# Will this change to a Trainium2 kernel pass its check?

The kernel runs 3 model parts in a row (sdxl, openelm, qwen317) on the 8 cores of one Trainium2 chip. It is written with Tile and Bass and kept as a source tree under src/, which a build step joins into one file. The check builds it, runs it in the instruction-level simulator with the race detector on, and compares the outputs with a reference. The source before the change passes.

## The change

~~~diff
--- a/src/common/consts.py
+++ b/src/common/consts.py
@@ -9,8 +9,8 @@
     for j, half, par, q, jj in np.ndindex(2, 2, 2, 16, 2):
         out[64 * j + 32 * half + 16 * par + q, par, jj, 32 * (2 * j + jj) + 16 * half + q] = 1
     return out.reshape(P, 4 * P)
-def copy(k, out, in_):
-    return lambda: k.nc.sync.dma_start(out=out, in_=in_)
+def copy(k, out, in_, engine=None):
+    return lambda: (engine or k.nc.sync).dma_start(out=out, in_=in_)
 def early(k):
     nc = k.nc
     k.ident, k.minus_half, k.zeros, k.ones = (k.tile(n) for n in ("ident", "minus_half", "zeros", "ones"))
--- a/src/openelm/load.py
+++ b/src/openelm/load.py
@@ -12,8 +12,8 @@
 def mask_inputs(k):
     own, keys = token_tables()
     own, keys = k.nc.inline_tensor(own, name="o_own_tokens"), k.nc.inline_tensor(keys, name="o_key_tokens")
-    own = copy(k, k.tile("o_qtok")[:], own[bass.ds(k.pid, 1), :].rearrange("a p -> p a"))
-    return [own, copy(k, k.tile("o_ktok")[:], keys[0, :].partition_broadcast(P))]
+    own = copy(k, k.tile("o_qtok")[:], own[bass.ds(k.pool_pid, 1), :].rearrange("a p -> p a"), k.nc.gpsimd)
+    return [own, copy(k, k.tile("o_ktok")[:], keys[0, :].partition_broadcast(P), k.nc.gpsimd)]
 def mask(k):
     nc, qtok, ktok, out = k.nc, k.tile("o_qtok"), k.tile("o_ktok"), k.tile("o_mask")
     nc.vector.tensor_scalar(out=out[:], in0=ktok[:], scalar1=qtok[:], scalar2=cfg.MASKED, op0=ALU.is_gt, op1=ALU.mult)
@@ -21,10 +21,10 @@
     ins, raw, g, out = k.ins, k.tile("o_cs_in"), k.tile("o_g_in"), []
     for n, name in enumerate(("openelm_cos", "openelm_sin")):
         for half in range(2):
-            src = ins[name][bass.ds(k.pid * 16 + 128 * half, 16), :]
-            out.append(copy(k, raw[16 * half : 16 * half + 16, 32 * n : 32 * n + 32], src))
+            src = ins[name][bass.ds(k.pool_pid * 16 + 128 * half, 16), :]
+            out.append(copy(k, raw[16 * half : 16 * half + 16, 32 * n : 32 * n + 32], src, k.nc.gpsimd))
     for n, name in enumerate(("openelm_g_qn", "openelm_g_kn")):
-        out.append(copy(k, g[:, n, :], ins[name][:].partition_broadcast(P)))
+        out.append(copy(k, g[:, n, :], ins[name][:].partition_broadcast(P), k.nc.gpsimd))
     return out
 def rope(k):
     nc, raw, cs, g, out = k.nc, k.tile("o_cs_in"), k.tile("o_cs32"), k.tile("o_g_in"), k.tile("o_rope")
@@ -46,7 +46,7 @@
         row = k.tile(f"o_row_{name}")
         for j in range(4):
             src = k.ins[f"openelm_{name}"][j * cfg.PIECE : (j + 1) * cfg.PIECE]
-            out.append(copy(k, row[32 * j : 32 * j + 32, :], src.partition_broadcast(32)))
+            out.append(copy(k, row[32 * j : 32 * j + 32, :], src.partition_broadcast(32), k.nc.gpsimd))
     return out
 def halves(k):
     nc = k.nc
--- a/src/qwen317/plan.py
+++ b/src/qwen317/plan.py
@@ -1,6 +1,6 @@
 from src.common.core import BF16, F32
 from src.sdxl.plan import region
-START = {"gate": ["o_attn"] * 6, "up": ["o_attn"] + ["o_ffn0"] * 5}
+START = {"gate": ["o_attn"] * 4 + ["o_ffn0"] * 2, "up": ["o_ffn0"] * 3 + ["q_in"] * 3}
 REGIONS = [
     region("q_weigh", [2, 128], F32, "start", "q_in"),
     *[region(f"q_w{n}{j}", [3 if j < 5 else 1, 768], BF16, START[n][j], "q_ffn") for n in ("gate", "up") for j in range(6)],
--- a/src/schedule.py
+++ b/src/schedule.py
@@ -20,8 +20,7 @@
 from src.sdxl.plan import REGIONS
 LOADS = [
     "s_wk", "s_wv", "s_wq", "s_mem", "s_wckv", *[f"s_wo{g}" for g in range(4)],
-    *[f"s_w{n}{j}{c}" for n in ("cq", "co") for j in range(2) for c in range(2)],
-    *[f"s_w{n}{j}" for n in ("gate", "up", "down") for j in range(2)],
+    *[f"s_wcq{j}{c}" for j in range(2) for c in range(2)], *[f"s_w{n}{j}" for n in ("co", "gate", "up") for j in range(2)], "s_wdown",
     "o_wq0", "o_wq1", "o_wkv", "o_wo0", "o_wo1", *[f"o_w{n}{c}" for n in ("gate", "up", "down") for c in range(2)],
     *[f"q_w{n}{j}" for n in ("gate", "up") for j in range(6)], "q_wdown0", "q_wdown1",
 ]
@@ -33,14 +32,15 @@
     k.stream.gate(k.arrived)
     k.stream.pump()
 def sdxl(k):
-    k.pid = k.nc.sync.partition_id()
+    k.pid, k.pool_pid = k.nc.sync.partition_id(), k.nc.gpsimd.partition_id()
     load.x_tiles(k)
     load.columns(k)
     consts.early(k)
     qkv.prepare(k)
     k.exchange.open(["s_kv_peer", "s_mix_all", "s_ckv_all"])
     o_load.halves(k)
-    small = vectors.load(k) + load.own_rows(k) + consts.late(k) + o_load.rope_inputs(k) + o_load.mask_inputs(k) + o_load.gains(k) + q_load.row_weights(k)
+    small = vectors.load(k) + load.own_rows(k) + consts.late(k) + q_load.row_weights(k)
+    k.later = o_load.rope_inputs(k) + o_load.mask_inputs(k) + o_load.gains(k)
     k.nc.gpsimd.tensor_copy(k.tile("s_cols32")[:], k.tile("s_cols")[:])
     k.stream.pump(until="s_wq")
     k.stream.small = small
--- a/src/sdxl/ffn.py
+++ b/src/sdxl/ffn.py
@@ -32,7 +32,7 @@
     hid, part = k.tile(f"s_hid{par}"), k.tile(f"s_part{par}")
     for half in range(2):
         lhs = lambda mt, rows: hid[:, mt, half * P : (half + 1) * P]
-        rhs = lambda c, mt, rows: k.tile(f"s_wdown{c // 2}")[:, mt, c % 2 * 320 : c % 2 * 320 + 320]
+        rhs = lambda c, mt, rows: k.tile("s_wdown")[:, mt, c * 320 : (c + 1) * 320]
         yield from mlp.down(k, banks, [part[:, j, half, :] for j in range(4)], lhs, rhs, [P] * cfg.HT, cfg.QUARTER)
 def send_parts(k, par):
     part = k.tile(f"s_part{par}")
--- a/src/sdxl/load.py
+++ b/src/sdxl/load.py
@@ -30,12 +30,11 @@
         out[f"s_wo{g}"] = cut(lambda t: t[:, :, 0:2, :], tiled(src[0:256, :]), 2) + cut(lambda t: t[0:64, :, 2, :], src[256:320, :], 2)
     for j in range(2):
         rows = slice(j * cfg.SPLIT, (j + 1) * cfg.SPLIT)
-        for name in ("cq", "co"):
-            for c, (part, src) in enumerate(cut(whole, tiled(w(name)[rows, :]), 2)):
-                out[f"s_w{name}{j}{c}"] = [(whole, src)]
+        for c, (part, src) in enumerate(cut(whole, tiled(w("cq")[rows, :]), 2)):
+            out[f"s_wcq{j}{c}"] = [(whole, src)]
+        out[f"s_wco{j}"] = [(whole, tiled(w("co")[rows, :]))]
         for name in ("gate", "up"):
             out[f"s_w{name}{j}"] = [(whole, tiled(w(name)[rows, :]))]
-    for c in range(2):
-        out[f"s_wdown{c}"] = [(whole, tiled(w("down")[:, c * cfg.SPLIT : (c + 1) * cfg.SPLIT]))]
+    out["s_wdown"] = [(whole, tiled(w("down")))]
     return out
 
--- a/src/sdxl/oproj.py
+++ b/src/sdxl/oproj.py
@@ -38,7 +38,7 @@
     mT = k.tile("s_mixcT")
     steps = [(j, m) for j in range(2) for m in range(5)]
     out = rows_bank(k)
-    weight = lambda n, j: k.tile(f"s_wco{n[0]}{j}")[:, n[1], :]
+    weight = lambda n, j: k.tile(f"s_wco{n[0]}")[:, n[1], j * cfg.SPLIT : (j + 1) * cfg.SPLIT]
     project(k, out, steps, lambda n: mT[:, n[1], 64 * n[0] : 64 * n[0] + 64], weight, cfg.SPLIT, bias="sdxl_b_co")
     k.nc.vector.tensor_add(pair(k.tile("s_x2")[:]), out, pair(k.tile("s_x1")[:]))
 
--- a/src/sdxl/plan.py
+++ b/src/sdxl/plan.py
@@ -26,9 +26,9 @@
     region("s_wckv", [2, 16, 160], BF16, "start", "s_ckv"),
     *[region(f"s_wo{g}", [2, 3, 640], BF16, "s_attn", "s_oproj") for g in range(4)],
     *[region(f"s_wcq{j}{c}", [5, 640], BF16, "s_ckv", "s_cq") for j in range(2) for c in range(2)],
-    *[region(f"s_wco{j}{c}", [5, 640], BF16, "s_oproj", "s_co") for j in range(2) for c in range(2)],
+    *[region(f"s_wco{j}", [5, 1280], BF16, "s_oproj", "s_co") for j in range(2)],
     *[region(f"s_w{n}{j}", [5, 640], BF16, "s_oproj", "o_wo") for n in ("gate", "up") for j in range(2)],
-    *[region(f"s_wdown{c}", [5, 640], BF16, "s_cq", "o_wo") for c in range(2)],
+    region("s_wdown", [5, 1280], BF16, "s_cq", "o_wo"),
 ]
 WORK = [
     *[region(f"s_xt{t}", [1280], BF16, "start", "s_ln1") for t in range(2)],
--- a/src/sdxl/selfattn.py
+++ b/src/sdxl/selfattn.py
@@ -39,6 +39,8 @@
 def attend(k):
     ckv.prepare(k)
     vectors.turn(k)
+    for load in k.later:
+        load()
     outs = [k.bank("acc", [P, 5, 65]) for _ in range(2)]
     for n in range(len(PAIRS) + 2):
         if n < len(PAIRS):
~~~

## Review

The diff merges the s_wco and s_wdown entries of LOADS, moves small loads from k.stream.small into k.later, and sets k.pool_pid in src/schedule.py. This look follows that hunk: in which order do the sdxl phases run, and where are the stream and the memory imported?

~~~text
$ cat -n src/schedule.py | sed -n '1,80p'
1	from src.common import consts, vectors
2	from src.common.arena import Arena
3	from src.common.core import Core
4	from src.common.exchange import Exchange
5	from src.common.mlp import run
6	from src.common.order import Filler, warm
7	from src.common.stages import AT
8	from src.common.stream import Stream
9	from src.openelm import attn as o_attn
10	from src.openelm import ffn as o_ffn
11	from src.openelm import inputs as o_inputs
12	from src.openelm import load as o_load
13	from src.openelm import plan as o_plan
14	from src.openelm import qkv as o_qkv
15	from src.qwen317 import ffn as q_ffn
16	from src.qwen317 import inputs as q_inputs
17	from src.qwen317 import load as q_load
18	from src.qwen317 import plan as q_plan
19	from src.sdxl import ckv, crossattn, ffn, ln1, load, oproj, qkv, selfattn
20	from src.sdxl.plan import REGIONS
21	LOADS = [
22	    "s_wk", "s_wv", "s_wq", "s_mem", "s_wckv", *[f"s_wo{g}" for g in range(4)],
23	    *[f"s_w{n}{j}{c}" for n in ("cq", "co") for j in range(2) for c in range(2)],
24	    *[f"s_w{n}{j}" for n in ("gate", "up", "down") for j in range(2)],
25	    "o_wq0", "o_wq1", "o_wkv", "o_wo0", "o_wo1", *[f"o_w{n}{c}" for n in ("gate", "up", "down") for c in range(2)],
26	    *[f"q_w{n}{j}" for n in ("gate", "up") for j in range(6)], "q_wdown0", "q_wdown1",
27	]
28	LAST = ["s_y_all0", "o_y_all0", "o_y_all1", "q_y_all"]
29	def at(k, stage):
30	    k.arena.now = AT[stage]
31	    k.stream.pump()
32	def resume(k):
33	    k.stream.gate(k.arrived)
34	    k.stream.pump()
35	def sdxl(k):
36	    k.pid = k.nc.sync.partition_id()
37	    load.x_tiles(k)
38	    load.columns(k)
39	    consts.early(k)
40	    qkv.prepare(k)
41	    k.exchange.open(["s_kv_peer", "s_mix_all", "s_ckv_all"])
42	    o_load.halves(k)
43	    small = vectors.load(k) + load.own_rows(k) + consts.late(k) + o_load.rope_inputs(k) + o_load.mask_inputs(k) + o_load.gains(k) + q_load.row_weights(k)
44	    k.nc.gpsimd.tensor_copy(k.tile("s_cols32")[:], k.tile("s_cols")[:])
45	    k.stream.pump(until="s_wq")
46	    k.stream.small = small
47	    k.arena.set_banks(tr=(0, 1, 6, 7), warm=(5,))
48	    at(k, "s_ln1")
49	    k.stream.flush()
50	    warm(k, 16)
51	    ln1.run(k)
52	    at(k, "s_qkv")
53	    k.arena.set_banks(tr=(0, 1), mm=(2, 3, 4, 5), acc=(6, 7), stat=(7,), row=(2, 4), warm=(6,))
54	    qkv.run(k)
55	    k.arena.now = AT["s_attn"]
56	    selfattn.attend(k)
57	    resume(k)
58	    k.arena.now = AT["s_ckv"]
59	    ckv.project(k)
60	    x1 = oproj.begin(k)
61	    o_load.rope(k)
62	    o_load.mask(k)
63	    warm(k, 5)
64	    k.arena.now = AT["s_oproj"]
65	    oproj.self_out(k, x1)
66	    resume(k)
67	    k.exchange.open(["s_h3T_all1", "s_h3T_all0", "s_part_all1"])
68	    at(k, "s_cq")
69	    ffn.prepare(k)
70	    crossattn.queries(k)
71	    at(k, "s_cattn")
72	    crossattn.attend(k)
73	    at(k, "s_co")
74	    oproj.cross_out(k)
75	    at(k, "s_ln3")
76	    ffn.norm_and_gather(k)
77	    k.arena.now = AT["s_ffn1"]
78	    k.arena.set_banks(tr=(0, 1), mm=(4, 5, 2, 3), wide=(6,), stat=(7,), warm=(7,))
79	    y1 = ffn.begin(k, 1, "wide")
80	    warm(k, 12)
~~~

src/schedule.py showed the sdxl phases up to s_ffn1 (lines 35-80), k.stream.pump at stages, k.stream.gate(k.arrived) in resume, and the imports of Arena and Stream from src/common (lines 2 and 8). This look follows k.stream.pump and k.stream.small of the diff: when does the stream issue each load, on which queue, and what bounds it?

~~~text
$ cat -n src/common/stream.py | sed -n '1,70p'
1	from src.common.order import after
2	class Stream:
3	    def __init__(self, k, loads, depth=4):
4	        self.k, self.todo, self.count, self.gates, self.small = k, list(loads), 0, [], []
5	        self.sems = [k.tc.alloc_semaphore(f"stream{n}") for n in range(depth)]
6	    def gate(self, inst):
7	        self.gates = [inst.ins]
8	    def start(self, engine=None, small=3):
9	        k, (name, parts) = self.k, self.todo.pop(0)
10	        tile, sem = k.tile(name), self.sems[self.count % len(self.sems)]
11	        self.count += 1
12	        with k.tc.tile_critical(name=f"load_{name}", done={(sem, 16 * len(parts)): [tile]}) as section:
13	            for part, src in parts:
14	                (engine or k.nc.sync).dma_start(out=part(tile), in_=src).then_inc(sem, 16)
15	        for inst in self.gates:
16	            after(k.tc, section, inst, "the stream pauses for an exchange")
17	        for _ in range(min(small, len(self.small))):
18	            self.small.pop(0)()
19	    def flush(self):
20	        while self.small:
21	            self.small.pop(0)()
22	    def pump(self, until=None):
23	        k = self.k
24	        while self.todo and k.arena.regions[self.todo[0][0]].first <= k.arena.now:
25	            name = self.todo[0][0]
26	            self.start()
27	            if name == until:
28	                break
~~~

The imports at lines 2 and 8 of src/schedule.py name the Arena and the Stream, and k.arena.now is set there per stage. This look follows k.arena: how does a tile get its offset, and what happens when a region is not yet free?

~~~text
$ cat -n src/common/arena.py | sed -n '1,80p'
1	from concourse import mybir
2	from src.common.stages import ORDER
3	SBUF_BYTES = 191 * 1024
4	BANKS = 8
5	BANK_BYTES = 2048
6	SIZES = {mybir.dt.float32: 4, mybir.dt.bfloat16: 2}
7	class Region:
8	    def __init__(self, name, shape, dtype, first, last, offset=None):
9	        self.name, self.shape, self.dtype, self.first, self.last, self.offset = name, shape, dtype, first, last, offset
10	        size = SIZES[dtype]
11	        for n in shape[1:]:
12	            size *= n
13	        self.bytes = -(-size // 32) * 32
14	    def meets(self, other):
15	        return self.first <= other.last and other.first <= self.last
16	def pack(regions, capacity=SBUF_BYTES):
17	    placed = [r for r in regions if r.offset is not None]
18	    for r in sorted(regions, key=lambda r: (r.first - r.last - 1) * r.bytes):
19	        if r.offset is not None:
20	            continue
21	        busy = sorted((o.offset, o.offset + o.bytes) for o in placed if o.meets(r))
22	        at = 0
23	        for lo, hi in busy:
24	            if at + r.bytes <= lo:
25	                break
26	            at = max(at, hi)
27	        assert at + r.bytes <= capacity, f"no room for {r.name} ({r.bytes} bytes, stages {r.first} to {r.last}) at {at}"
28	        r.offset = at
29	        placed.append(r)
30	    return {r.name: r for r in regions}
31	class Arena:
32	    def __init__(self, sbuf, psum, regions):
33	        self.sbuf, self.psum, self.regions, self.now, self.serial = sbuf, psum, pack(regions), 0, 0
34	        self.banks, self.turn = {}, {}
35	    def check(self, name):
36	        r = self.regions[name]
37	        assert r.first <= self.now <= r.last, f"{name} is planned for {ORDER[r.first]} to {ORDER[r.last]}, not {ORDER[self.now]}"
38	    def tile(self, name):
39	        r = self.regions[name]
40	        return self.sbuf.tile(list(r.shape), r.dtype, name=name, offset=r.offset)
41	    def set_banks(self, **groups):
42	        self.banks, self.turn = groups, dict.fromkeys(groups, 0)
43	    def bank(self, group, shape, dtype=mybir.dt.float32):
44	        choice = self.banks[group]
45	        first = choice[self.turn[group] % len(choice)]
46	        self.turn[group] += 1
47	        self.serial += 1
48	        return self.psum.tile(list(shape), dtype, name=f"{group}_{self.serial}", offset=first * BANK_BYTES)
~~~

src/common/arena.py lines 16-30 place regions by first fit between stages and assert a fit; src/common/stream.py lines 22-28 hold the queue behind its head. Open hazards: fit, starved loads, semaphore reuse, late small loads. This look follows START: which later stages pump the stream in src/schedule.py?

~~~text
$ cat -n src/schedule.py | sed -n '77,156p'
77	    k.arena.now = AT["s_ffn1"]
78	    k.arena.set_banks(tr=(0, 1), mm=(4, 5, 2, 3), wide=(6,), stat=(7,), warm=(7,))
79	    y1 = ffn.begin(k, 1, "wide")
80	    warm(k, 12)
81	    run(ffn.hidden(k, 1, "mm"))
82	    resume(k)
83	    run(ffn.down(k, 1, "mm"))
84	    ffn.send_parts(k, 1)
85	    at(k, "s_red1")
86	    k.arena.set_banks(tr=(0, 1), mm=(2, 3, 6), bg=(4, 5), wide=(6, 3), acc=(7,), stat=(7,), warm=(7,))
87	    k.filler.add(ffn.background(k, 0, "bg"))
88	    k.filler.take(4)
89	    ffn.reduce(k, 1, y1)
90	    k.stream.gate(k.arrived)
91	def openelm(k):
92	    k.exchange.open(["o_kvT_all", "o_h2T_all"])
93	    at(k, "o_in")
94	    k.nc.gpsimd.memset(k.tile("o_V")[:, :, :, 64:65], 1.0)
95	    o_inputs.run(k)
96	    at(k, "o_qkv")
97	    o_qkv.run(k)
98	    at(k, "o_kv")
99	    o_qkv.share_kv(k)
100	    k.arena.now = AT["o_attn"]
101	    k.exchange.zero(["s_y_all1"])
102	    o_attn.attend(k)
103	    resume(k)
104	    at(k, "o_wo")
105	    o_attn.project(k)
106	    k.filler.drain()
107	    warm(k, 10)
108	    k.arena.now = AT["o_ffn0"]
109	    k.exchange.open(["o_part_all0", "o_part_all1", "q_hT_all", "s_part_all0", "s_y_all1"])
110	    ffn.send_parts(k, 0)
111	    ffn.send_out(k, 1)
112	    k.exchange.zero(LAST)
113	    run(o_ffn.work(k, 0, "mm"))
114	    resume(k)
115	    k.filler.add(o_ffn.work(k, 1, "bg"))
116	    k.filler.take(6)
117	    at(k, "o_red0")
118	    o_ffn.total(k, 0, "wide")
119	    k.stream.gate(k.arrived)
120	    at(k, "q_in")
121	    q_inputs.run(k)
122	    q_inputs.residual(k)
123	    ffn.reduce(k, 0, ffn.begin(k, 0, "wide"))
124	    k.filler.drain()
125	    k.exchange.open(["q_part_all", *LAST])
126	def qwen(k):
127	    k.arena.now = AT["q_ffn"]
128	    k.arena.set_banks(tr=(0, 1), mm=(2, 3, 6, 7), bg=(4, 5), wide=(0, 1))
129	    q_ffn.run(k, lambda: (ffn.send_out(k, 0), k.exchange.to_first("o_y_all0", k.tile("o_y0")[:])))
130	    o_ffn.total(k, 1, "bg")
131	    k.exchange.to_first("o_y_all1", k.tile("o_y1")[:])
132	    for par in (1, 0):
133	        ffn.store(k, par)
134	    o_ffn.store(k, 0)
135	    at(k, "q_out")
136	    q_ffn.finish(k)
137	    q_ffn.store(k)
138	    o_ffn.store(k, 1)
139	def run_all(tc, ins, outs):
140	    k = Core(tc, ins, outs)
141	    with tc.sbuf_pool(name="arena", bufs=1) as sbuf, tc.psum_pool(name="banks", bufs=1) as psum, tc.manual_schedule():
142	        k.arena = Arena(sbuf, psum, REGIONS + o_plan.REGIONS + q_plan.REGIONS)
143	        loads = {**load.weights(k), **o_load.weights(k), **q_load.weights(k)}
144	        k.stream = Stream(k, [(name, loads[name]) for name in LOADS])
145	        k.exchange, k.filler = Exchange(k), Filler()
146	        sdxl(k)
147	        openelm(k)
148	        qwen(k)
149	        k.exchange.close()
~~~

src/schedule.py lines 108-125 showed pumps inside resume at line 114 and at lines 117 and 120, so the o_ffn0 and q_in loads have a pump. The diff moves the loads of o_qtok, o_ktok, o_cs_in, o_g_in and o_row_* and changes other regions; this look asks for the size and stages of each region in src/.

~~~text
$ grep -rnE 'region\(|^ORDER|^AT|START|^def region|Region\(' src
src/sdxl/plan.py:4:def region(name, shape, dtype, first, last):
src/sdxl/plan.py:5:    return Region(name, [P, *shape], dtype, AT[first], AT[last])
src/sdxl/plan.py:7:    region("ident", [128], BF16, "start", "end"),
src/sdxl/plan.py:8:    region("zeros", [512], BF16, "start", "end"),
src/sdxl/plan.py:9:    region("minus_half", [1], F32, "start", "end"),
src/sdxl/plan.py:10:    region("ones", [128], BF16, "start", "q_in"),
src/sdxl/plan.py:11:    region("regroup", [64], BF16, "start", "s_oproj"),
src/sdxl/plan.py:12:    region("vector_rows", [128], BF16, "start", "s_ckv"),
src/sdxl/plan.py:13:    region("vectors", [66], F32, "s_attn", "q_in"),
src/sdxl/plan.py:14:    region("bias_rows", [3, 1280], BF16, "start", "q_in"),
src/sdxl/plan.py:15:    region("group_sums", [2, 128], F32, "start", "end"),
src/sdxl/plan.py:16:    region("spread", [4, 128], F32, "start", "q_in"),
src/sdxl/plan.py:19:    region("s_cols", [2, 10], BF16, "start", "s_qkv"),
src/sdxl/plan.py:20:    region("s_cols32", [2, 10], F32, "start", "s_qkv"),
src/sdxl/plan.py:21:    region("s_xown", [1280], BF16, "start", "s_oproj"),
src/sdxl/plan.py:24:    *[region(f"s_w{n}", [10, 320], BF16, "start", "s_qkv") for n in "qkv"],
src/sdxl/plan.py:25:    region("s_mem", [2048], BF16, "start", "s_ckv"),
src/sdxl/plan.py:26:    region("s_wckv", [2, 16, 160], BF16, "start", "s_ckv"),
src/sdxl/plan.py:27:    *[region(f"s_wo{g}", [2, 3, 640], BF16, "s_attn", "s_oproj") for g in range(4)],
src/sdxl/plan.py:28:    *[region(f"s_wcq{j}{c}", [5, 640], BF16, "s_ckv", "s_cq") for j in range(2) for c in range(2)],
src/sdxl/plan.py:29:    *[region(f"s_wco{j}{c}", [5, 640], BF16, "s_oproj", "s_co") for j in range(2) for c in range(2)],
src/sdxl/plan.py:30:    *[region(f"s_w{n}{j}", [5, 640], BF16, "s_oproj", "o_wo") for n in ("gate", "up") for j in range(2)],
src/sdxl/plan.py:31:    *[region(f"s_wdown{c}", [5, 640], BF16, "s_cq", "o_wo") for c in range(2)],
src/sdxl/plan.py:34:    *[region(f"s_xt{t}", [1280], BF16, "start", "s_ln1") for t in range(2)],
src/sdxl/plan.py:35:    *[region(f"s_xn{t}", [1280], BF16, "s_ln1", "s_ln1") for t in range(2)],
src/sdxl/plan.py:36:    *[region(f"s_ln1_small{t}", [32], F32, "s_ln1", "s_ln1") for t in range(2)],
src/sdxl/plan.py:37:    region("s_hT", [10, 256], BF16, "s_ln1", "s_qkv"),
src/sdxl/plan.py:38:    region("s_QT", [3, 256], BF16, "s_qkv", "s_attn"),
src/sdxl/plan.py:39:    region("s_kv", [1418], BF16, "start", "s_attn"),
src/sdxl/plan.py:40:    region("s_kv_peer", [1418], BF16, "start", "s_attn"),
src/sdxl/plan.py:41:    *[region(f"s_P{n}", [512], BF16, "s_attn", "s_attn") for n in range(4)],
src/sdxl/plan.py:42:    *[region(f"s_PT{n}", [4, 128], BF16, "s_attn", "s_attn") for n in range(4)],
src/sdxl/plan.py:43:    region("s_nmax", [10], F32, "s_attn", "s_attn"),
src/sdxl/plan.py:44:    region("s_rec", [10], F32, "s_attn", "s_attn"),
src/sdxl/plan.py:45:    region("s_mix", [2, 320], BF16, "s_attn", "s_oproj"),
src/sdxl/plan.py:46:    region("s_mix_all", [8, 320], BF16, "start", "s_oproj"),
src/sdxl/plan.py:47:    region("s_mixO", [3, 256], BF16, "s_oproj", "s_oproj"),
src/sdxl/plan.py:48:    region("s_memT", [16, 128], BF16, "s_attn", "s_ckv"),
src/sdxl/plan.py:49:    region("s_ckv", [2, 160], BF16, "s_ckv", "s_cq"),
src/sdxl/plan.py:50:    region("s_ckv_all", [8, 2, 160], BF16, "start", "s_cattn"),
(138 lines in all)
~~~

Forty of 138 lines came, up to src/sdxl/plan.py line 50; they place s_wco at s_oproj to s_co and s_wdown at s_cq to o_wo, but not the o_ tiles. In src/openelm: which stages hold o_qtok, o_ktok, o_cs_in, o_g_in and o_row_*, and who uses them?

~~~text
$ grep -rnE 'region\(|o_row_|o_qtok|o_ktok|o_cs_in|o_g_in' src/openelm
src/openelm/inputs.py:21:    rms_split(k, h[:], ps[:], cfg.EPS, cfg.WIDTH, [(k.sums[32], slice(0, cfg.PIECE))], "o_rms1", k.tile("o_row_g_a")[:], meanwhile=lambda: k.filler.take(2))
src/openelm/attn.py:50:    rms_split(k, h2[:], out[:], cfg.EPS, cfg.WIDTH, [(k.sums[32], slice(0, cfg.PIECE))], "o_rms2", k.tile("o_row_g_m")[:], meanwhile=lambda: k.filler.take(2))
src/openelm/plan.py:4:    region("o_cs_in", [64], BF16, "start", "s_oproj"),
src/openelm/plan.py:5:    region("o_cs32", [64], F32, "s_ckv", "s_oproj"),
src/openelm/plan.py:6:    region("o_g_in", [2, 64], BF16, "start", "s_oproj"),
src/openelm/plan.py:7:    region("o_rope", [2, 4, 64], F32, "s_ckv", "o_qkv"),
src/openelm/plan.py:8:    region("o_qtok", [1], F32, "start", "s_oproj"),
src/openelm/plan.py:9:    region("o_ktok", [256], F32, "start", "s_oproj"),
src/openelm/plan.py:10:    region("o_mask", [256], BF16, "s_ckv", "o_attn"),
src/openelm/plan.py:11:    region("o_row_g_a", [384], BF16, "start", "o_in"),
src/openelm/plan.py:12:    region("o_row_g_m", [384], BF16, "start", "o_wo"),
src/openelm/plan.py:13:    region("o_halves", [2, 128], BF16, "start", "q_ffn"),
src/openelm/plan.py:16:    *[region(f"o_wq{n}", [2, 3, 768], BF16, "s_ffn1", "o_qkv") for n in range(2)],
src/openelm/plan.py:17:    region("o_wkv", [2, 4, 3, 192], BF16, "s_ffn1", "o_qkv"),
src/openelm/plan.py:18:    *[region(f"o_wo{c}", [6, 768], BF16, "s_ffn1", "o_wo") for c in range(2)],
src/openelm/plan.py:19:    *[region(f"o_w{n}{c}", [2, 3, 448], BF16, "o_in", "q_ffn") for n in ("gate", "up") for c in range(2)],
src/openelm/plan.py:20:    *[region(f"o_wdown{c}", [4, 768], BF16, "o_in", "q_ffn") for c in range(2)],
src/openelm/plan.py:23:    *[region(f"o_rms{n}_small", [8], F32, s, s) for n, s in ((1, "o_in"), (2, "o_wo"))],
src/openelm/plan.py:24:    *[region(f"o_rms{n}_sq", [384], BF16, s, s) for n, s in ((1, "o_in"), (2, "o_wo"))],
src/openelm/plan.py:25:    region("o_h1", [384], BF16, "o_in", "o_in"),
src/openelm/plan.py:26:    region("o_h1T", [3, 128], BF16, "o_in", "o_qkv"),
src/openelm/plan.py:27:    region("o_sq", [4, 64], F32, "o_qkv", "o_qkv"),
src/openelm/plan.py:28:    region("o_qk_small", [16], F32, "o_qkv", "o_qkv"),
src/openelm/plan.py:29:    *[region(f"o_{n}", [4, 64], F32, "o_qkv", "o_qkv") for n in ("xr", "t1", "t2")],
src/openelm/plan.py:30:    region("o_qkv", [5, 64], BF16, "o_qkv", "o_kv"),
src/openelm/plan.py:31:    region("o_QT", [12, 32], BF16, "o_kv", "o_attn"),
src/openelm/plan.py:32:    region("o_kvT", [128], BF16, "o_kv", "o_wo"),
src/openelm/plan.py:33:    region("o_kvT_all", [8, 96], BF16, "s_red1", "o_attn"),
src/openelm/plan.py:34:    region("o_vT", [3, 256], BF16, "o_attn", "o_attn"),
src/openelm/plan.py:35:    region("o_V", [2, 3, 65], BF16, "o_in", "o_attn"),
src/openelm/plan.py:36:    *[region(f"o_p{n}", [256], BF16, "o_attn", "o_attn") for n in range(3)],
src/openelm/plan.py:37:    region("o_small", [8], F32, "o_attn", "o_attn"),
src/openelm/plan.py:38:    region("o_pT", [6, 128], BF16, "o_attn", "o_attn"),
src/openelm/plan.py:39:    region("o_mix", [3, 64], BF16, "o_attn", "o_wo"),
src/openelm/plan.py:40:    region("o_mixT", [6, 32], BF16, "o_wo", "o_wo"),
src/openelm/plan.py:41:    region("o_h2", [384], BF16, "o_wo", "o_wo"),
src/openelm/plan.py:42:    region("o_h2T", [3, 128], BF16, "o_wo", "o_red0"),
src/openelm/plan.py:43:    region("o_x1", [384], F32, "o_wo", "q_ffn"),
src/openelm/plan.py:44:    region("o_h2T_all", [8, 384], BF16, "s_red1", "q_ffn"),
src/openelm/plan.py:45:    *[region(f"o_act{n}", [128], BF16, "o_ffn0", "q_ffn") for n in range(2)],
(54 lines in all)
~~~

src/openelm/plan.py lines 4-13 keep all delayed tiles planned from start, into s_oproj or later, so their bytes are reserved meanwhile. Open: fit, semaphore reuse, the gpsimd queue. From the gpsimd engine and pump(until) in the diff and schedule: which DMAs, semaphores and gpsimd instructions does src hold?

~~~text
$ grep -rnE 'gpsimd|\.start\(|k\.arrived|dma_start|pool_pid|alloc_semaphore|wait_ge' src
src/sdxl/selfattn.py:17:        k.arrived = made
src/sdxl/ckv.py:24:    k.nc.gpsimd.memset(k.tile("s_Vc")[:, :, 64:65], 1.0)
src/sdxl/ffn.py:12:        k.nc.gpsimd.tensor_copy(out, column(k, name).rearrange("p (j m) -> p m j", m=5))
src/sdxl/ffn.py:49:    k.arrived = chain(k.nc, ps[:], ((k.ident[:], got[:, r, :]) for r in range(8)), first=False)
src/sdxl/ffn.py:59:            k.nc.sync.dma_start(out=rows[par, half, :, :, j4 * 320 : (j4 + 1) * 320], in_=every[at : at + 16, :, :])
src/sdxl/load.py:8:        nc.sync.dma_start(out=k.tile(f"s_xt{t}")[:], in_=x[bass.ds(k.pid % 2 * cfg.HALF + t * P, P), :])
src/sdxl/load.py:14:        k.nc.scalar.dma_start(out=k.tile("s_cols")[:, n, :], in_=k.ins[f"sdxl_{name}"].rearrange("(p k) -> p k", p=P))
src/sdxl/qkv.py:10:    k.nc.gpsimd.memset(keys(kv)[64:128, 2, :], 0.0)
src/sdxl/qkv.py:11:    k.nc.gpsimd.memset(values(kv)[:, :, :, 64:65], 1.0)
src/sdxl/oproj.py:23:                k.arrived = made
src/qwen317/inputs.py:13:        k.nc.sync.dma_start(out=x[to : to + 16, at % 256 : at % 256 + n], in_=y[frm : frm + 16, src % 384 : src % 384 + n])
src/qwen317/ffn.py:14:    k.stream.gate(k.arrived)
src/qwen317/ffn.py:33:        engine = (k.nc.sync, k.nc.scalar, k.nc.gpsimd)[j % 3]
src/qwen317/ffn.py:34:        engine.dma_start(out=rows[:, :, j * cfg.PIECE : (j + 1) * cfg.PIECE], in_=every[16 * j : 16 * j + 16, :, :])
src/schedule.py:33:    k.stream.gate(k.arrived)
src/schedule.py:44:    k.nc.gpsimd.tensor_copy(k.tile("s_cols32")[:], k.tile("s_cols")[:])
src/schedule.py:90:    k.stream.gate(k.arrived)
src/schedule.py:94:    k.nc.gpsimd.memset(k.tile("o_V")[:, :, :, 64:65], 1.0)
src/schedule.py:119:    k.stream.gate(k.arrived)
src/common/stream.py:5:        self.sems = [k.tc.alloc_semaphore(f"stream{n}") for n in range(depth)]
src/common/stream.py:14:                (engine or k.nc.sync).dma_start(out=part(tile), in_=src).then_inc(sem, 16)
src/common/stream.py:26:            self.start()
src/common/mlp.py:10:            k.arrived = first
src/common/consts.py:13:    return lambda: k.nc.sync.dma_start(out=out, in_=in_)
src/common/consts.py:18:    nc.gpsimd.memset(k.minus_half[:], -0.5)
src/common/consts.py:19:    nc.gpsimd.memset(k.zeros[:], 0.0)
src/common/consts.py:20:    nc.gpsimd.memset(k.ones[0:1, :], 1.0)
src/common/consts.py:22:    nc.gpsimd.tensor_copy(k.tile("regroup")[0:64, :].rearrange("p (h r q) -> p h q r", h=2, r=2), view(k.ident))
src/common/exchange.py:10:            self.k.nc.gpsimd.memset(self.k.tile(n)[:], 0.0)
src/common/exchange.py:44:                self.k.nc.gpsimd.tensor_copy(dst[:, 0, :], src)
src/common/norms.py:7:    k.nc.gpsimd.tensor_scalar_add(out, var, eps)
src/common/norms.py:8:    k.nc.gpsimd.tensor_tensor(out=out, in0=out, in1=k.minus_half[:], op=ALU.pow)
src/common/norms.py:30:    nc.gpsimd.tensor_tensor(out=rstd, in0=rstd, in1=k.minus_half[:], op=ALU.pow)
src/openelm/attn.py:15:        k.arrived = nc.tensor.matmul(banks[u][:], q, kvT[:64, :, 32 * u : 32 * u + 32], start=False, stop=True)
src/openelm/ffn.py:16:    k.arrived = chain(k.nc, ps[:], ((k.tile("o_halves")[0:64, half, :], got[0:64, r, :]) for r in range(8)))
src/openelm/ffn.py:22:        k.nc.sync.dma_start(out=rows[half, :, :, j * cfg.PIECE : (j + 1) * cfg.PIECE], in_=every[at : at + 16, :, :])
src/openelm/load.py:57:    nc.gpsimd.dma_start(out=k.tile("o_halves")[0:64, :, :].rearrange("p h q -> p (h q)"), in_=table[:, :])
src/openelm/qkv.py:21:    nc.gpsimd.tensor_tensor(out=s[:, 8:12], in0=s[:, 4:8], in1=k.minus_half[:].to_broadcast([P, 4]), op=ALU.pow)
~~~

src shows the stream gates as tensor-engine results (src/common/mlp.py line 10 and src/openelm/ffn.py line 16 set k.arrived), and no other writer for the delayed tiles. Fit is open at src/common/arena.py line 27. From the list of regions: which regions of sdxl and qwen317 remain?

~~~text
$ grep -rnE 'region\(f?"(q_|s_([^wPkmrQnxlhc]|x[^otn]|h[^T]|ln[^1]|c[^ko]|m[^ei]|mi[^x]|mix[^O_"]|mem[^T"]|n[^m]|k[^v]|r[^e]|r[^e])|o_\{).*|region\(.*"(o_ffn0|o_red0|q_in|q_ffn|q_out)", "(o|q|e)|^ORDER|^AT|^    "(start|s_|o_|q_)[a-z0-9_]*", "s_' src
src/sdxl/plan.py:51:    *[region(f"s_c{n}", [1280], BF16, "s_cq", "s_cq") for n in "kv"],
src/sdxl/plan.py:52:    region("s_kcT", [10, 128], BF16, "s_cq", "s_cattn"),
src/sdxl/plan.py:53:    region("s_Vc", [20, 65], BF16, "s_cq", "s_cattn"),
src/sdxl/plan.py:54:    *[region(f"s_x{n}", [640], F32, a, b) for n, a, b in ((1, "s_oproj", "s_co"), (2, "s_co", "q_in"))],
src/sdxl/plan.py:55:    region("s_ln2_small", [32], F32, "s_oproj", "s_oproj"),
src/sdxl/plan.py:56:    region("s_h2", [640], BF16, "s_oproj", "s_oproj"),
src/sdxl/plan.py:57:    region("s_h2T", [5, 128], BF16, "s_oproj", "s_cq"),
src/sdxl/plan.py:58:    region("s_qc", [640], BF16, "s_cq", "s_cq"),
src/sdxl/plan.py:59:    region("s_qcT", [5, 128], BF16, "s_cq", "s_cattn"),
src/sdxl/plan.py:60:    region("s_cmax", [10], F32, "s_cattn", "s_cattn"),
src/sdxl/plan.py:61:    region("s_crec", [10], F32, "s_cattn", "s_cattn"),
src/sdxl/plan.py:64:    region("s_mixc", [640], BF16, "s_cattn", "s_cattn"),
src/sdxl/plan.py:65:    region("s_mixcT", [5, 128], BF16, "s_cattn", "s_co"),
src/sdxl/plan.py:66:    region("s_ln2_t", [5, 128], F32, "s_oproj", "s_oproj"),
src/sdxl/plan.py:67:    region("s_ln3_t", [10, 32], F32, "s_ln3", "s_ln3"),
src/sdxl/plan.py:68:    region("s_gb_m", [2, 10], F32, "s_cq", "s_ln3"),
src/sdxl/plan.py:69:    region("s_ln3_small", [32], F32, "s_ln3", "s_ln3"),
src/sdxl/plan.py:70:    region("s_h3", [640], BF16, "s_ln3", "s_ln3"),
src/sdxl/plan.py:71:    *[region(f"s_h3T{par}", [10, 32], BF16, "s_ln3", "s_red1") for par in range(2)],
src/sdxl/plan.py:72:    region("s_h3T_all1", [8, 320], BF16, "s_oproj", "s_ffn1"),
src/sdxl/plan.py:73:    region("s_h3T_all0", [8, 320], BF16, "s_oproj", "o_wo"),
src/sdxl/plan.py:74:    *[region(f"s_act{n}", [256], BF16, "s_ffn1", "o_wo") for n in range(2)],
src/sdxl/plan.py:75:    region("s_hid1", [5, 256], BF16, "s_ffn1", "s_ffn1"),
src/sdxl/plan.py:76:    region("s_hid0", [5, 256], BF16, "s_red1", "o_wo"),
src/sdxl/plan.py:77:    region("s_part1", [4, 2, 320], BF16, "s_ffn1", "o_qkv"),
src/sdxl/plan.py:78:    region("s_part_all1", [8, 320], BF16, "s_oproj", "s_red1"),
src/sdxl/plan.py:79:    region("s_part0", [4, 2, 320], BF16, "s_red1", "o_red0"),
src/sdxl/plan.py:80:    region("s_part_all0", [8, 320], BF16, "o_ffn0", "q_in"),
src/sdxl/plan.py:81:    region("s_y1", [320], BF16, "s_red1", "o_red0"),
src/sdxl/plan.py:82:    region("s_y_all1", [8, 320], BF16, "o_attn", "q_out"),
src/sdxl/plan.py:83:    region("s_y0", [320], BF16, "q_in", "end"),
src/sdxl/plan.py:84:    region("s_y_all0", [8, 320], BF16, "o_ffn0", "end"),
src/qwen317/plan.py:5:    region("q_weigh", [2, 128], F32, "start", "q_in"),
src/qwen317/plan.py:6:    *[region(f"q_w{n}{j}", [3 if j < 5 else 1, 768], BF16, START[n][j], "q_ffn") for n in ("gate", "up") for j in range(6)],
src/qwen317/plan.py:7:    *[region(f"q_wdown{c}", [6, 1024], BF16, "q_ffn", "q_ffn") for c in range(2)],
src/qwen317/plan.py:8:    region("q_rms_small", [8], F32, "q_in", "q_in"),
src/qwen317/plan.py:9:    region("q_rms_sq", [384], BF16, "q_in", "q_in"),
src/qwen317/plan.py:10:    region("q_h", [384], BF16, "q_in", "q_in"),
src/qwen317/plan.py:11:    region("q_hT", [16, 16], BF16, "q_in", "q_ffn"),
src/qwen317/plan.py:12:    region("q_hT_all", [8, 256], BF16, "o_ffn0", "q_ffn"),
(61 lines in all)
~~~

Those lines gave most remaining regions, though not src/sdxl/plan.py 62-63, src/qwen317/plan.py from 13, src/openelm/plan.py past line 45, or the stage order. Packing needs them. From the s_wco and s_wdown hunks and the names printed: what are the remaining regions, the stage order, and the readers of the merged weights?

~~~text
$ grep -rnE 'ORDER|AT =|"s_ln1", "s_qkv", |s_ln1 s_qkv|region\(f?"(q_([a-gi-qs-vx-z]|h[^T"]|\{)|o_(part|y|act|t[^1]|[de])|s_P[c_]|s_pc|s_P\{n\}c)|^    [^ r*]*\*?\[?region\(f?"s_(Pc|PcT|p|PT)|SPLIT =|HT =|s_wco|s_wdown|s_w\{|def cut|def tiled|def whole|whole =|\.pump\(|\.start\(' src
src/sdxl/config.py:10:HT = HID // 128
src/sdxl/config.py:12:SPLIT = WIDTH // 2
src/sdxl/plan.py:24:    *[region(f"s_w{n}", [10, 320], BF16, "start", "s_qkv") for n in "qkv"],
src/sdxl/plan.py:29:    *[region(f"s_wco{j}{c}", [5, 640], BF16, "s_oproj", "s_co") for j in range(2) for c in range(2)],
src/sdxl/plan.py:30:    *[region(f"s_w{n}{j}", [5, 640], BF16, "s_oproj", "o_wo") for n in ("gate", "up") for j in range(2)],
src/sdxl/plan.py:31:    *[region(f"s_wdown{c}", [5, 640], BF16, "s_cq", "o_wo") for c in range(2)],
src/sdxl/plan.py:42:    *[region(f"s_PT{n}", [4, 128], BF16, "s_attn", "s_attn") for n in range(4)],
src/sdxl/plan.py:62:    region("s_Pc", [10, 128], BF16, "s_cattn", "s_cattn"),
src/sdxl/plan.py:63:    region("s_PcT", [10, 128], BF16, "s_cattn", "s_cattn"),
src/sdxl/plan.py:77:    region("s_part1", [4, 2, 320], BF16, "s_ffn1", "o_qkv"),
src/sdxl/plan.py:78:    region("s_part_all1", [8, 320], BF16, "s_oproj", "s_red1"),
src/sdxl/plan.py:79:    region("s_part0", [4, 2, 320], BF16, "s_red1", "o_red0"),
src/sdxl/plan.py:80:    region("s_part_all0", [8, 320], BF16, "o_ffn0", "q_in"),
src/sdxl/ffn.py:28:    weight = lambda i, n, cols: k.tile(f"s_w{('gate', 'up')[i]}{n % 2}")[:, n // 2, cols]
src/sdxl/ffn.py:35:        rhs = lambda c, mt, rows: k.tile(f"s_wdown{c // 2}")[:, mt, c % 2 * 320 : c % 2 * 320 + 320]
src/sdxl/load.py:17:def tiled(ap):
src/sdxl/load.py:19:def cut(part, ap, pieces):
src/sdxl/load.py:24:    whole = lambda t: t[:]
src/sdxl/load.py:25:    out = {f"s_w{n}": [(whole, blocked(w(n), 10))] for n in ("q", "k", "v")}
src/sdxl/load.py:35:                out[f"s_w{name}{j}{c}"] = [(whole, src)]
src/sdxl/load.py:37:            out[f"s_w{name}{j}"] = [(whole, tiled(w(name)[rows, :]))]
src/sdxl/load.py:39:        out[f"s_wdown{c}"] = [(whole, tiled(w("down")[:, c * cfg.SPLIT : (c + 1) * cfg.SPLIT]))]
src/sdxl/oproj.py:41:    weight = lambda n, j: k.tile(f"s_wco{n[0]}{j}")[:, n[1], :]
src/qwen317/plan.py:13:    region("q_x", [256], BF16, "q_in", "q_out"),
src/qwen317/plan.py:14:    *[region(f"q_act{n}", [128], BF16, "q_ffn", "q_ffn") for n in range(2)],
src/qwen317/plan.py:15:    region("q_hid", [6, 128], BF16, "q_ffn", "q_ffn"),
src/qwen317/plan.py:16:    region("q_part", [4, 512], BF16, "q_ffn", "end"),
src/qwen317/plan.py:17:    region("q_part_all", [8, 256], BF16, "q_in", "q_out"),
src/qwen317/plan.py:18:    region("q_y", [256], BF16, "q_out", "end"),
src/qwen317/plan.py:19:    region("q_y_all", [8, 256], BF16, "o_ffn0", "end"),
src/qwen317/ffn.py:15:    k.stream.pump()
src/schedule.py:23:    *[f"s_w{n}{j}{c}" for n in ("cq", "co") for j in range(2) for c in range(2)],
src/schedule.py:24:    *[f"s_w{n}{j}" for n in ("gate", "up", "down") for j in range(2)],
src/schedule.py:31:    k.stream.pump()
src/schedule.py:34:    k.stream.pump()
src/schedule.py:45:    k.stream.pump(until="s_wq")
src/common/stages.py:1:ORDER = [
src/common/stages.py:2:    "start", "s_ln1", "s_qkv", "s_attn", "s_ckv", "s_oproj", "s_cq", "s_cattn", "s_co", "s_ln3", "s_ffn1",
src/common/stages.py:5:AT = {name: n for n, name in enumerate(ORDER)}
src/common/arena.py:2:from src.common.stages import ORDER
(49 lines in all)
~~~

src/common/stages.py line 2 gave the order up to s_ffn1, the rest of it was not printed, and the q_ rows gave sizes; src/openelm/plan.py past line 45 is unread. Fit hangs on stage q_ffn, where two 12288-byte q_wdown tiles are placed. From src/openelm/plan.py: which regions follow line 45?

~~~text
$ cat -n src/openelm/plan.py | sed -n '44,64p'
44	    region("o_h2T_all", [8, 384], BF16, "s_red1", "q_ffn"),
45	    *[region(f"o_act{n}", [128], BF16, "o_ffn0", "q_ffn") for n in range(2)],
46	    region("o_hid0", [4, 128], BF16, "o_ffn0", "o_ffn0"),
47	    region("o_hid1", [4, 128], BF16, "o_ffn0", "q_ffn"),
48	    region("o_part0", [4, 384], BF16, "o_ffn0", "q_ffn"),
49	    region("o_part1", [4, 384], BF16, "o_ffn0", "q_out"),
50	    *[region(f"o_part_all{h}", [8, 384], BF16, "o_ffn0", "q_ffn") for h in range(2)],
51	    region("o_y0", [384], BF16, "o_red0", "q_out"),
52	    region("o_y1", [384], BF16, "q_ffn", "end"),
53	    *[region(f"o_y_all{h}", [8, 384], BF16, "o_ffn0", "end") for h in range(2)],
54	]
55	REGIONS = SMALL + WEIGHTS + WORK
~~~

src/openelm/plan.py lines 45-53 completed the plan: stage q_ffn sums to 182176 bytes of 195584 and first fit over the new stages leaves q_wdown at 152064 and 164352. Repacking moves peer-written tiles, so from k.exchange.open in src/schedule.py: what does it hand to tc.collective, and what waits for a peer's write?

~~~text
$ cat -n src/common/exchange.py | sed -n '1,75p'
1	from concourse import mybir
2	from concourse.replica_groups import get_cc_xor_peer_info
3	from src.common.core import CORES
4	GROUPS = [list(range(CORES))]
5	class Exchange:
6	    def __init__(self, k):
7	        self.k, self.block, self.cc, self.sems = k, None, None, {}
8	    def zero(self, names):
9	        for n in names:
10	            self.k.nc.gpsimd.memset(self.k.tile(n)[:], 0.0)
11	    def open(self, names):
12	        self.close()
13	        tiles = [self.k.tile(n) for n in names]
14	        self.block = self.k.tc.collective(replica_groups=GROUPS, shared_outs=[t[:] for t in tiles], sems=len(names))
15	        self.cc = self.block.__enter__()
16	        self.sems = dict(zip(names, self.cc.sems))
17	    def close(self):
18	        if self.block is not None:
19	            self.block.__exit__(None, None, None)
20	            self.block = None
21	    def _broadcast(self, name, src, dst, hold, **form):
22	        dst = self.k.tile(name)[:] if dst is None else dst
23	        inc = self.cc.remote_dma_broadcast_einops(dst, src, remote_sem=self.sems[name], **form)
24	        return self.cc.wait_inc(self.sems[name], inc, acquire=[dst], block_collective=hold)
25	    def gather(self, name, src, pattern, dst=None, hold=False):
26	        return self._broadcast(name, src, dst, hold, repeat=pattern)
27	    def scatter(self, name, src, pattern, dst=None, hold=False):
28	        return self._broadcast(name, src, dst, hold, rearrange=pattern)
29	    def swap(self, name, src):
30	        dst, sem = self.k.tile(name)[:], self.sems[name]
31	        for arm in self.k.tc.SwitchCoreId([mybir.EngineType.Pool], n=128):
32	            peer = get_cc_xor_peer_info(arm.logical, 1)
33	            self.cc.remote_dma(dst, src, remote_sem=sem, pid=peer.peer_pid, routing_id=peer.peer_routing_id, dma_engine_mask=peer.peer_dma_mask)
34	        return self.cc.wait_inc(sem, bin(peer.peer_dma_mask).count("1"), acquire=[dst])
35	    def to_first(self, name, src):
36	        dst, sem = self.k.tile(name), self.sems[name]
37	        for arm in self.k.tc.SwitchCoreId([mybir.EngineType.Pool], n=128):
38	            rank = arm.logical % CORES
39	            if rank:
40	                peer = get_cc_xor_peer_info(arm.logical, rank)
41	                self.cc.remote_dma(dst[:, rank, :], src, remote_sem=sem, pid=peer.peer_pid, routing_id=peer.peer_routing_id, dma_engine_mask=peer.peer_dma_mask)
42	            else:
43	                peers = [get_cc_xor_peer_info(arm.logical + r, r) for r in range(1, CORES)]
44	                self.k.nc.gpsimd.tensor_copy(dst[:, 0, :], src)
45	                self.cc.wait_inc(sem, sum(bin(p.peer_dma_mask).count("1") for p in peers), acquire=[dst[:]])
~~~

src/common/exchange.py lines 11-16 hand the opened tiles to tc.collective as shared_outs, and _broadcast (lines 21-24) calls wait_inc on the tile's semaphore with acquire=[dst]; what that collective waits for was not shown there. From the stream and exchange lines: what do docs say of tile_critical done counts, shared_outs, and gpsimd DMAs?

~~~text
$ grep -rnE 'tile_critical|done=|shared_outs|gpsimd.*(DMA|dma|queue)|SWDGE|manual_schedule|semaphore race|sbuf_pool.*offset|offset=' docs
(library or docs, not printed)
~~~

The docs lines pointed to docs/trainium-docs/engines/05-dma-engines.md lines 149-200: the software-queue rules bind raw Bass and semaphores that a Tile kernel itself attaches to a gpsimd DMA, while on those that Tile assigns Tile keeps them; and with two DMAs in flight on one semaphore, a wait for the first can pass before all its data is there. Those lines did not show what tile_critical or shared_outs wait for, so both stay open. The packing is closed by arithmetic. Does the changed kernel pass?

## Verdict

1. The change merges s_wco and s_wdown, starts q_wgate4, q_wgate5, q_wup0 and q_wup3 to q_wup5 at later stages, and moves the OpenELM small loads to gpsimd, with rope, mask and gain loads issued in attend.
2. Memory: src/common/arena.py 16-30 asserts the fit. Stage q_ffn sums to 182176 of 195584 bytes. First fit puts q_wdown at 152064 and 164352, up3 and up4 at 177664 and 182272, and q_wup5 at 191520 (end 193056), so no assertion is expected.
3. Late loads: src/openelm/plan.py 4-12 reserves their tiles from start to at least s_oproj. attend (src/schedule.py 56) issues them before rope and mask (61-62), so the bytes are theirs; Tile likely orders reader after DMA, as no own semaphore is attached.
4. Starvation: pumps at src/schedule.py 114, 117 and 120 reach o_ffn0 and q_in; src/qwen317/ffn.py 15 pumps again for q_wdown.
5. Blocking: the gate at line 119 is a tensor-engine result traced before the pump at 120 (src/openelm/ffn.py 16), so no cycle is seen.
6. Values: co keeps row half n[0] and column half j; down column c*320 equals (c//2)*640+(c%2)*320.
7. Open: stream semaphores still rotate by four (src/common/stream.py 10-12), and how Tile orders two loads on one, or shared_outs against old occupants of repacked bytes, was not read. Stream reuse weighs most; its 16*len(parts) count per load is kept, so a pass is likely.

Forecast: passes.

## The check

~~~text
tile_stack_sdxl_openelm_qwen317.py: 36 modules, 1369 lines
Relative error of output 0 in the simulator: 4.970e-03
Relative error of output 1 in the simulator: 6.183e-03
Relative error of output 2 in the simulator: 7.302e-03
1 passed
~~~

## What the pass rests on

The changed kernel passed; the build fits. The delayed loads, which k.stream.small issued by the flush at src/schedule.py line 49 at the latest, are now issued in attend, still before o_load.rope and o_load.mask. Does Tile or the simulator library report a read of a tile that nothing has written, and where?

~~~text
$ grep -rnE 'uninitiali[sz]ed|never (been )?written|before (it is|being|any) writ|unwritten|potentially conflicting' lib/concourse
(library or docs, not printed)
~~~

The lib lines pointed to lib/concourse/bass_interp_rust.pyi lines 453-462: by default the interpreter's shadow memory raises on a read that finds bytes not yet written, or written last through a different tensor; no Tile build message was among them. From the rope and mask names of the diff: which engines in src/openelm/load.py read o_cs_in, o_g_in, o_qtok and o_ktok first?

~~~text
$ cat -n src/openelm/load.py | sed -n '12,58p'
12	def mask_inputs(k):
13	    own, keys = token_tables()
14	    own, keys = k.nc.inline_tensor(own, name="o_own_tokens"), k.nc.inline_tensor(keys, name="o_key_tokens")
15	    own = copy(k, k.tile("o_qtok")[:], own[bass.ds(k.pool_pid, 1), :].rearrange("a p -> p a"), k.nc.gpsimd)
16	    return [own, copy(k, k.tile("o_ktok")[:], keys[0, :].partition_broadcast(P), k.nc.gpsimd)]
17	def mask(k):
18	    nc, qtok, ktok, out = k.nc, k.tile("o_qtok"), k.tile("o_ktok"), k.tile("o_mask")
19	    nc.vector.tensor_scalar(out=out[:], in0=ktok[:], scalar1=qtok[:], scalar2=cfg.MASKED, op0=ALU.is_gt, op1=ALU.mult)
20	def rope_inputs(k):
21	    ins, raw, g, out = k.ins, k.tile("o_cs_in"), k.tile("o_g_in"), []
22	    for n, name in enumerate(("openelm_cos", "openelm_sin")):
23	        for half in range(2):
24	            src = ins[name][bass.ds(k.pool_pid * 16 + 128 * half, 16), :]
25	            out.append(copy(k, raw[16 * half : 16 * half + 16, 32 * n : 32 * n + 32], src, k.nc.gpsimd))
26	    for n, name in enumerate(("openelm_g_qn", "openelm_g_kn")):
27	        out.append(copy(k, g[:, n, :], ins[name][:].partition_broadcast(P), k.nc.gpsimd))
28	    return out
29	def rope(k):
30	    nc, raw, cs, g, out = k.nc, k.tile("o_cs_in"), k.tile("o_cs32"), k.tile("o_g_in"), k.tile("o_rope")
31	    nc.vector.tensor_copy(cs[:32, :], raw[:32, :])
32	    ps = k.bank("stat", [P, 64])
33	    nc.tensor.matmul(ps[:], k.sums[32][:32, :], cs[:32, :], start=True, stop=True)
34	    cos, sin = ps[:, 0:32], ps[:, 32:64]
35	    for head in (0, 3):
36	        gain, scale = g[:, head // 3, :], cfg.SCALE if head < 3 else 1.0
37	        for lo, hi, sign in ((0, 32, -1.0), (32, 0, 1.0)):
38	            into, other = slice(lo, lo + 32), slice(hi, hi + 32)
39	            nc.vector.scalar_tensor_tensor(out=out[:, 0, head, into], in0=cos, scalar=scale, in1=gain[:, into], op0=ALU.mult, op1=ALU.mult)
40	            nc.vector.scalar_tensor_tensor(out=out[:, 1, head, into], in0=sin, scalar=scale * sign, in1=gain[:, other], op0=ALU.mult, op1=ALU.mult)
41	    for head in (1, 2):
42	        nc.vector.tensor_copy(out[:, :, head, :], out[:, :, 0, :])
43	def gains(k):
44	    out = []
45	    for name in ("g_a", "g_m"):
46	        row = k.tile(f"o_row_{name}")
47	        for j in range(4):
48	            src = k.ins[f"openelm_{name}"][j * cfg.PIECE : (j + 1) * cfg.PIECE]
49	            out.append(copy(k, row[32 * j : 32 * j + 32, :], src.partition_broadcast(32), k.nc.gpsimd))
50	    return out
51	def halves(k):
52	    nc = k.nc
53	    half_rows = np.zeros((64, 2, P), np.float32)
54	    for j, half, q in np.ndindex(4, 2, 16):
55	        half_rows[16 * j + q, half, 32 * j + 16 * half + q] = 1
56	    table = nc.inline_tensor(half_rows.reshape(64, 2 * P), name="o_half_rows")
57	    nc.gpsimd.dma_start(out=k.tile("o_halves")[0:64, :, :].rearrange("p h q -> p (h q)"), in_=table[:, :])
58	def weights(k):
~~~

src/openelm/load.py line 31 has nc.vector copy o_cs_in and line 19 has it read o_ktok and o_qtok, and lines 39 and 40 have it read o_g_in through gain; lines 15, 16, 25 and 27 hold the gpsimd loads of these four tiles. Which engine waits for the loads follows from traced order alone, likely. If k.later is issued after o_load.mask instead of inside attend, what does the check report?

The loop in attend traces the delayed gpsimd loads before o_load.rope and o_load.mask at src/schedule.py lines 61 and 62. Tile likely derives the vector engine's wait on each load from that traced order, as the loads carry no semaphore of the kernel. With the loop placed after o_load.mask, the copy at src/openelm/load.py line 31 precedes its loads, has none of them to wait for, and should read unwritten bytes of o_cs_in, while the loads wait for the readers instead.

~~~diff
--- a/src/schedule.py
+++ b/src/schedule.py
@@ -60,6 +60,8 @@
     x1 = oproj.begin(k)
     o_load.rope(k)
     o_load.mask(k)
+    for late in k.later:
+        late()
     warm(k, 5)
     k.arena.now = AT["s_oproj"]
     oproj.self_out(k, x1)
--- a/src/sdxl/selfattn.py
+++ b/src/sdxl/selfattn.py
@@ -39,8 +39,6 @@
 def attend(k):
     ckv.prepare(k)
     vectors.turn(k)
-    for load in k.later:
-        load()
     outs = [k.bank("acc", [P, 5, 65]) for _ in range(2)]
     for n in range(len(PAIRS) + 2):
         if n < len(PAIRS):
~~~

Likely a bad read in the simulator: the build should succeed, then the uninitialized-read check should stop at the vector copy of src/openelm/load.py line 31, reading o_cs_in before any load has written it.

~~~text
tile_stack_sdxl_openelm_qwen317.py: 36 modules, 1369 lines
E   concourse.bass_interp.WorkerFailure: Worker process crashed during simulation: 1 (exit code 1), 2 (exit code 1), 3 (exit code 1), 4 (exit code 1), 5 (exit code 1), 6 (exit code 1), 7 (exit code 1), 8 (exit code 1)
E   Worker 1 raised RuntimeError: Attempt to read data for sbuf tensor o_cs_in_143 (id: 25) accessed memory that's uninitialized [len(self.mem_ids) = 191]
E   caused by RuntimeError: in instruction I-771: OpDebugInfo(OpDebugInfoData { op_name: None, tensorizer_id: None, filename: Some("tile_stack_sdxl_openelm_qwen317.py"), lineno: Some(699), bass_funcname: Some("openelm_load__rope"), kernel_name: Some("test_tile_stack_sdxl_openelm_qwen317:timed_kernel"), 
E   (The other workers' errors are in this exception's `raised`, and on stderr.)
1 failed
~~~

## Why

The change passed with the delayed loads of o_cs_in, o_g_in, o_qtok and o_ktok traced in attend (src/sdxl/selfattn.py), which src/schedule.py calls at line 56, before o_load.rope and o_load.mask at lines 61 and 62. src/openelm/plan.py reserves these four tiles from start to s_oproj. With the loop moved after o_load.mask, all eight workers crashed; worker 1 named an uninitialized read of o_cs_in in openelm_load__rope. That run bears out the order for o_cs_in. It does not isolate the wait on the gpsimd loads, the other delayed tiles, the new packing, the merged weights or the reuse of the four stream semaphores. In these runs, rope held where the loads of o_cs_in were traced before it, and failed where they were traced after it.

Read before the verdict: src/schedule.py:1-80, src/common/stream.py:1-70, src/common/arena.py:1-80, src/schedule.py:77-156, src/openelm/plan.py:44-64, src/common/exchange.py:1-75.
